# Will this change to a Trainium2 kernel pass its check?

The kernel runs 3 model parts in a row (qwen306, citri, f5) on the 8 cores of one Trainium2 chip. It is written with Tile and Bass and kept as a source tree under src/, which a build step joins into one file. The check builds it, runs it in the instruction-level simulator with the race detector on, and compares the outputs with a reference. The source before the change passes.

## The change

~~~diff
--- a/src/citri/output.py
+++ b/src/citri/output.py
@@ -2,23 +2,18 @@
 from src.common import kit
 from src.citri.config import CT
 from src.common.mm import turn_blocks
-from src.common.order import Section
 from src.qwen306 import late
 ACT = mybir.ActivationFunctionType
-def own_rows(k):
+def own_rows(k, s):
     nc, t, c, ar = k.nc, k.t, k.consts, k.arena
-    with Section(k, "own_rows") as s:
-        k.late.down(s, 0, 5)
-        k.late.down(s, 1, 3)
-        late.rows(k, s, 0, 64, 1)
-        turned = s.pe(turn_blocks(s, ar.bank16(6), [t["y1T"][:, i, :] for i in range(CT)]))
-        k.late.take(s, 0, 5)
-        k.late.take(s, 1, 3)
+    qwen = late.rows(k, s, 0, 64, 1)
+    turned = s.pe(turn_blocks(s, ar.bank16(6), [t["y1T"][:, i, :] for i in range(CT)]))
+    def take():
+        qwen()
         s.act.need(turned)
         m = s.act(nc.scalar.copy(t["y1all"][0:88, 0], ar.bank16(6)[0:88, 0:768]))
-        nc.scalar.preload_act_table(ACT.Exp)
         s.ends_at(m, t["y1all"], ar.psum[3])
-        s.ends_at(turned, t["y1T"], c.ident)
+    return take
 def rows(k):
     y = k.t["y1all"]
     return [(y[lo:hi], y[lo:hi, 0]) for lo, hi in ((0, 64), (72, 88))]
--- a/src/f5/attention.py
+++ b/src/f5/attention.py
@@ -1,6 +1,6 @@
 from concourse import mybir
 from src.common.mm import blocks, chain, cols, turn_blocks
-from src.common.norm import spread_rstd
+from src.common.norm import rstd_diagonal, spread
 from src.common.order import Section
 from src.common.warm import warm
 from src.f5.setup import scale_weights
@@ -11,27 +11,35 @@
     with Section(k, "f5_centre") as s:
         m = s.dve(nc.vector.scalar_tensor_tensor(out=f["hS"][:], in0=ar.bank(2)[:, 0:64].unsqueeze(1).to_broadcast([128, 6, 64]), scalar=-1.0, in1=k.t["y1T"][:, :, 0:64], op0=ALU.mult, op1=ALU.add))
         s.ends_at(m, f["hS"], ar.psum[1], k.t["y1T"])
-def norm(k):
+def norm(k, rows, fill):
     nc, f, ar = k.nc, k.f, k.arena
     with Section(k, "f5_norm") as s:
         k.late.project(s, "up", 2, 4)
         sq = s.act(nc.scalar.activation(f["sq"][:, 0:6, :], f["hS"][:], ACT.Square))
-        wide, m = spread_rstd(k, s, [f["sq"][:, i % 6, :] for i in range(KT)], [sq] * KT, 64, 1.0, EPS, 7, f["rs"], f["dg"])
+        rest = rstd_diagonal(k, s, [f["sq"][:, i % 6, :] for i in range(KT)], [sq] * KT, 64, 1.0, EPS, 7, f["rs"], f["dg"])
+        next(rest)
+        k.late.product(s, 2, 4)
+        take = rows(s)
+        wide, m = spread(k, s, f["dg"], 64, 7, next(rest))
         s.act.need(m)
         m = s.act(nc.scalar.copy(f["rsS"][:], wide))
         s.ends_at(m, f["rsS"], f["sq"], ar.psum[3], f["hS"])
-        k.late.product(s, 2, 4)
+        take()
+        nc.scalar.preload_act_table(ACT.Exp)
+        k.late.down(s, 0, 5)
+        k.late.take(s, 0, 5)
         marks = [s.dve(nc.vector.tensor_scalar(out=f["xb"][:, i, :], in0=k.t["y1T"][:, source(i), 0:64], scalar1=f["mb"][:, i : i + 1], scalar2=None, op0=ALU.add)) for i in range(KT)]
         s.ends_at(marks[-1], f["xb"], f["mb"], k.t["y1T"])
         s.ends_at(s.dve(nc.vector.memset(f["V"][:], 1.0)), f["V"])
         scale_weights(k, s)
+        s.sp.need(m)
+        k.stream.pump(s, fill)
 def qkv(k):
     with Section(k, "f5_qkv") as s:
         project_qkv(k, s)
 def project_qkv(k, s):
     nc, f, c, ar = k.nc, k.f, k.consts, k.arena
     item, loaded = k.stream.use(s, "fqkv")
-    warm(k, s, WARM["gather"], 5)
     s.pe.need(loaded)
     rstd = f["rsA"][:].rearrange("p r t -> p (r t)")
     biased, out = [], []
@@ -46,7 +54,7 @@
     def rope(j):
         s.pe.need(biased[j])
         m = s.pe(nc.tensor.matmul(ar.bank(3 + j), f["turn"][:], f["qb"][:, j, :], start=True, stop=True))
-        warm(k, s, WARM["turn"], 5)
+        k.late.down(s, 1, 7, ((1,), (2, 3))[j])
         s.dve.need(biased[j])
         a = s.dve(nc.vector.tensor_tensor(out=f["t1"][:, j, :], in0=f["qb"][:, j, :], in1=f["cosT"][:], op=ALU.mult))
         s.dve.need(m)
@@ -55,8 +63,8 @@
         out.append(s.dve(nc.vector.tensor_tensor(out=f["qkT"][:, j, :], in0=f["t1"][:, j, :], in1=f["t2"][:, j, :], op=ALU.add)))
     ready = [s.pe(project(j)) for j in range(3)]
     s.sp.need(ready[0])
-    k.stream.pump(s, "fdown1")
-    warm(k, s, WARM["turn"], 5)
+    k.stream.pump(s, "fdown0")
+    k.late.down(s, 1, 7, (0,))
     k.stream.free(s, "fqkv", ready[2])
     s.ends_at(ready[2], f["hA"])
     bias(0, ready[0], 1.0)
@@ -64,6 +72,7 @@
     rope(0)
     rope(1)
     read = bias(2, ready[2], 1.0)
+    k.late.take(s, 1, 7)
     s.ends_at(read, f["rsA"])
     s.ends_at(out[1], *(f[n] for n in ("t1", "t2", "turn", "cosT", "sinT", "qkT")), ar.psum[2])
     s.ends_at(biased[2], f["bias"], f["qn"], f["qb"])
@@ -172,7 +181,6 @@
         return self.out[last]
 def attention(k):
     with Section(k, "f5_attention") as s:
-        done = Columns(k, s).run()
-        s.sp.need(done)
-        k.stream.pump(s, "fdown3")
+        k.stream.pump(s, "fdown1")
+        Columns(k, s).run()
 
--- a/src/f5/config.py
+++ b/src/f5/config.py
@@ -5,7 +5,7 @@
 EPS = 1e-6
 SCALE = 0.125
 PARTS, WIDE = 4, 256
-WARM = {"square": 4, "gather": 8, "turn": 3, "fill": 3, "mix": 12}
+WARM = {"square": 4, "fill": 3, "mix": 12}
 SHIFT_A, SCALE_A, GATE_A, SHIFT_M, SCALE_M, GATE_M = range(6)
 def source(i):
     return i % 6
--- a/src/f5/mlp.py
+++ b/src/f5/mlp.py
@@ -32,6 +32,7 @@
             m = chain(s, cols(bank, i % 2, 64), [(cols(blocks(wo[r // 4][0].t, 4)[:, r % 4, :], i), f["mA"][:, r, :]) for r in range(KT)])
             if i == 0:
                 s.sp.need(s.pe(m))
+                k.stream.pump(s, "fdown3")
         last = s.pe(m)
         s.dve.need(last)
         for i in pair:
--- a/src/f5/plan.py
+++ b/src/f5/plan.py
@@ -63,5 +63,5 @@
     wo = [(f"fwo{j}", 4096, [(cut(4), rows(ins["f5_w_o"][512 * j : 512 * (j + 1), :]))]) for j in range(2)]
     up = [(f"fup{j}", 4096, [(cut(8), rows(ins["f5_w_up"][:, 512 * j : 512 * (j + 1)]))]) for j in range(4)]
     down = [(f"fdown{j}", 4096, [(cut(4), rows(ins["f5_w_down"][512 * j : 512 * (j + 1), :]))]) for j in range(4)]
-    return mod, [qkv, wo[0], up[0], wo[1], *up[1:], *down]
+    return mod, [qkv, *wo, *up, *down]
 
--- a/src/qwen306/late.py
+++ b/src/qwen306/late.py
@@ -40,10 +40,10 @@
         m = s.dve(self.k.nc.vector.scalar_tensor_tensor(out=hid[:, 4 * g : 4 * g + 4, :].rearrange("p k n -> p (k n)"), in0=self.sil(g)[:], scalar=0.5, in1=self.four(bank), op0=ALU.mult, op1=ALU.mult))
         s.ends_at(m, hid, self.sil(g), self.k.arena.psum[bank // 2])
         return m
-    def down(self, s, half, bank):
+    def down(self, s, half, bank, tiles=range(4)):
         k, hid = self.k, self.k.q["hidL"]
         items = [k.stream.use(s, f"down{j}")[0].t for j in range(HT // 4)]
-        for i in range(4):
+        for i in tiles:
             pairs = [(cols(blocks(items[kk // 4], 4)[:, kk % 4, :], 4 * half + i), hid[:, kk, :]) for kk in range(HT)]
             m = chain(s, cols(k.arena.bank(bank), i, N), pairs)
         m = self.mark(s, ("down", half), s.pe(m))
@@ -64,16 +64,18 @@
     s.pe.need(ready)
     wide = k.arena.bank16(bank)
     done = s.pe(turn_blocks(s, wide, [q["y0T"][:, kk, 0:hi] for kk in range(KT)]))
-    s.act.need(done)
-    for i, (c0, c1) in enumerate(PIECES):
-        m = s.act(nc.scalar.copy(q[f"y0all{i}"][lo:hi, 0], wide[lo:hi, c0:c1]))
-        s.ends_at(m, q[f"y0all{i}"])
     s.ends_at(done, q["y0T"], k.consts.ident)
-    s.ends_at(m, k.arena.psum[bank // 2])
+    def take():
+        s.act.need(done)
+        for i, (c0, c1) in enumerate(PIECES):
+            m = s.act(nc.scalar.copy(q[f"y0all{i}"][lo:hi, 0], wide[lo:hi, c0:c1]))
+            s.ends_at(m, q[f"y0all{i}"])
+        s.ends_at(m, k.arena.psum[bank // 2])
+    return take
 def finish(k):
     nc, q = k.nc, k.q
     with Section(k, "qwen_late") as s:
         m = s.dve(nc.vector.tensor_tensor(out=q["y0T"][:, :, EARLY:128], in0=q["xL"][:], in1=q["partRL"][:], op=ALU.add))
         s.ends_at(m, q["xL"], q["partRL"])
-        rows(k, s, 64, 128, 6, m)
+        rows(k, s, 64, 128, 6, m)()
 
--- a/src/schedule.py
+++ b/src/schedule.py
@@ -57,10 +57,9 @@
     mod = (f["mod"][:].rearrange("p (r f) -> p r f", r=8), f["modS"][:], "R p f -> S p R f")
     with exchange(k, t["parts"][:], mod[0], sems=2) as x:
         block(k, 0)
-        k.stream.fill("cdown12")
         sums(k, x)
         x.all_gather(mod, sem=1)
-    gate(k, 0, "fup1")
+    gate(k, 0, "fwo1")
     entry = [(f["hA"][:].rearrange("p r k t -> p r (k t)"), f["hS"][:].rearrange("p k t -> p (k t)"), "R p f -> S p R f"), (f["rsA"][:], f["rsS"][:], "R p f -> S p R f")]
     with exchange(k, t["parts"][:], *(out for out, _, _ in entry), sems=3) as x:
         block(k, 1)
@@ -68,9 +67,8 @@
         gate(k, 1, None, lambda s: setup.prepare(k, s), lambda s, i, ready: setup.mean(k, s, i, ready))
         f5_attention.centre(k)
         x.gather_each(entry[0], sem=1)
-        f5_attention.norm(k)
+        f5_attention.norm(k, lambda s: citri_output.own_rows(k, s), "fup3")
         x.gather_each(entry[1], sem=2, wait=True)
-        citri_output.own_rows(k)
 def f5(k):
     f, q, rows = k.f, k.q, (qwen_output.rows(k, 0, 64), citri_output.rows(k))
     with exchange(k, f["mA"][:], q["partRL"][:], *(out[:, 1:] for move in rows for out, _ in move), sems=5) as x:
~~~

## Review

The change moves the own_rows work into f5 norm, except down and take of half 1, which go to f5 qkv; it splits late.rows into the transposes and a take, and shifts where stream.pump is called. What does src/schedule.py show about the order of sections around gate, norm and the f5 calls?

~~~text
$ cat -n src/schedule.py | sed -n '1,80p'
1	from src.citri import output as citri_output
2	from src.citri import halo
3	from src.citri import plan as cplan
4	from src.citri.gate import gate
5	from src.citri.mix import block, sums
6	from src.common.arena import KEEP
7	from src.common.exchange import exchange
8	from src.common.kit import ACT, DVE, SP
9	from src.f5 import attention as f5_attention
10	from src.f5 import mlp as f5_mlp
11	from src.f5 import output as f5_output
12	from src.f5 import plan as fplan
13	from src.f5 import setup
14	from src.f5.config import PARTS
15	from src.qwen306 import late
16	from src.qwen306 import mlp as qmlp
17	from src.qwen306 import output as qwen_output
18	from src.qwen306 import plan as qplan
19	from src.qwen306.attention import Woven
20	from src.qwen306.oproj import own_x
21	from src.qwen306.start import start, vectors
22	def plans(k):
23	    plan = k.arena.plan
24	    k.q = plan(qplan.TABLE, "q") | plan(qplan.IN_RING, "q", 0)
25	    k.t = plan(cplan.TABLE, "c") | plan(cplan.IN_RING, "c", 0)
26	    k.f = plan(fplan.TABLE, "f") | plan(fplan.KEPT, "f", KEEP)
27	    blocks, (mod, rest) = cplan.loads(k.ins), fplan.loads(k.ins)
28	    k.stream.plan([*qplan.loads(k.ins), *blocks[0], *mod])
29	    k.stream.plan(blocks[1], cplan.PLACES)
30	    k.stream.plan(rest, fplan.PLACES)
31	    k.late = late.Late(k)
32	def run(k):
33	    plans(k)
34	    qwen(k)
35	    citri(k)
36	    f5(k)
37	def qwen(k):
38	    q = k.q
39	    start(k)
40	    k.rank(SP, ACT)
41	    own_x(k)
42	    k.stream.fill("up2")
43	    vectors(k)
44	    with exchange(k, q["mixRB"][:], q["mixRA"][:], sems=2) as x:
45	        Woven(k).run("cup01")
46	        for sem, half in enumerate("BA"):
47	            x.all_to_all([tuple(q[f"mix{side}{half}"][:].rearrange("p r h t -> p r (h t)") for side in "RS")], "R p S f -> S p R f", sem=sem)
48	    k.rank(DVE)
49	    qmlp.own_pass(k)
50	    with exchange(k, q["partR0"][:], q["partR1"][:], k.t["eA"][:], sems=3) as x:
51	        qmlp.partner_pass(k, x)
52	        qmlp.finish(k)
53	        k.stream.fill("cse1")
54	        halo.gather(k, x, 2)
55	def citri(k):
56	    t, f = k.t, k.f
57	    mod = (f["mod"][:].rearrange("p (r f) -> p r f", r=8), f["modS"][:], "R p f -> S p R f")
58	    with exchange(k, t["parts"][:], mod[0], sems=2) as x:
59	        block(k, 0)
60	        k.stream.fill("cdown12")
61	        sums(k, x)
62	        x.all_gather(mod, sem=1)
63	    gate(k, 0, "fup1")
64	    entry = [(f["hA"][:].rearrange("p r k t -> p r (k t)"), f["hS"][:].rearrange("p k t -> p (k t)"), "R p f -> S p R f"), (f["rsA"][:], f["rsS"][:], "R p f -> S p R f")]
65	    with exchange(k, t["parts"][:], *(out for out, _, _ in entry), sems=3) as x:
66	        block(k, 1)
67	        sums(k, x)
68	        gate(k, 1, None, lambda s: setup.prepare(k, s), lambda s, i, ready: setup.mean(k, s, i, ready))
69	        f5_attention.centre(k)
70	        x.gather_each(entry[0], sem=1)
71	        f5_attention.norm(k)
72	        x.gather_each(entry[1], sem=2, wait=True)
73	        citri_output.own_rows(k)
74	def f5(k):
75	    f, q, rows = k.f, k.q, (qwen_output.rows(k, 0, 64), citri_output.rows(k))
76	    with exchange(k, f["mA"][:], q["partRL"][:], *(out[:, 1:] for move in rows for out, _ in move), sems=5) as x:
77	        x.to_zero(*rows, sem=1, after=3)
78	        x.to_partner((q["partRL"][:], q["partSL"][:]), sem=4)
79	        f5_attention.qkv(k)
80	        qwen_output.store(k, "A")
~~~

src/schedule.py shows norm at line 71 inside the second citri exchange, own_rows at line 73 after the waiting gather, then the f5 exchange with to_zero at line 77, to_partner at line 78 and qkv at line 79. What do the methods of Late in src/qwen306/late.py mark, need and release?

~~~text
$ cat -n src/qwen306/late.py | sed -n '1,80p'
1	from concourse import mybir
2	from src.common.mm import blocks, chain, cols, turn_blocks
3	from src.common.order import Section
4	from src.qwen306.config import EARLY, HT, KT, LATE, PIECES
5	ALU, ACT = mybir.AluOpType, mybir.ActivationFunctionType
6	N = 2 * LATE
7	class Late:
8	    def __init__(self, k):
9	        self.k, self.marks = k, {}
10	    def mark(self, s, key, mark):
11	        self.marks[key] = s, mark
12	        return mark
13	    def need(self, s, lane, *keys):
14	        lane.need(*(m for of, m in map(self.marks.get, keys) if of is s))
15	    def four(self, bank):
16	        return self.k.arena.bank(bank)[:, 0 : 4 * N]
17	    def sil(self, g):
18	        return self.k.q[f"silL{g % 2}"]
19	    def project(self, s, name, g, bank):
20	        k, h = self.k, self.k.q["h2L"]
21	        item, loaded = k.stream.use(s, f"{name}{g}")
22	        s.pe.need(loaded)
23	        for i in range(4):
24	            m = chain(s, cols(k.arena.bank(bank), i, N), [(cols(blocks(item.t, KT)[:, kk, :], i), h[:, :, kk, :]) for kk in range(KT)])
25	        m = self.mark(s, (name, g), s.pe(m))
26	        k.stream.free(s, f"{name}{g}", m)
27	        s.ends_at(m, h)
28	        return m
29	    def silu(self, s, g, bank):
30	        nc, sil = self.k.nc, self.sil(g)
31	        self.need(s, s.act, ("gate", g))
32	        m = s.act(nc.scalar.activation(sil[:], self.four(bank), ACT.Tanh, scale=0.5))
33	        s.dve.need(m)
34	        m = self.mark(s, ("silu", g), s.dve(nc.vector.scalar_tensor_tensor(out=sil[:], in0=sil[:], scalar=1.0, in1=self.four(bank), op0=ALU.add, op1=ALU.mult)))
35	        s.ends_at(m, sil, self.k.arena.psum[bank // 2])
36	        return m
37	    def product(self, s, g, bank):
38	        hid = self.k.q["hidL"]
39	        self.need(s, s.dve, ("up", g), ("silu", g))
40	        m = s.dve(self.k.nc.vector.scalar_tensor_tensor(out=hid[:, 4 * g : 4 * g + 4, :].rearrange("p k n -> p (k n)"), in0=self.sil(g)[:], scalar=0.5, in1=self.four(bank), op0=ALU.mult, op1=ALU.mult))
41	        s.ends_at(m, hid, self.sil(g), self.k.arena.psum[bank // 2])
42	        return m
43	    def down(self, s, half, bank):
44	        k, hid = self.k, self.k.q["hidL"]
45	        items = [k.stream.use(s, f"down{j}")[0].t for j in range(HT // 4)]
46	        for i in range(4):
47	            pairs = [(cols(blocks(items[kk // 4], 4)[:, kk % 4, :], 4 * half + i), hid[:, kk, :]) for kk in range(HT)]
48	            m = chain(s, cols(k.arena.bank(bank), i, N), pairs)
49	        m = self.mark(s, ("down", half), s.pe(m))
50	        for j in range(HT // 4):
51	            k.stream.free(s, f"down{j}", m)
52	        s.ends_at(m, hid)
53	    def take(self, s, half, bank):
54	        nc, q, four = self.k.nc, self.k.q, slice(4 * half, 4 * half + 4)
55	        acc = self.four(bank).rearrange("p (k n) -> p k n", k=4)
56	        self.need(s, s.act, ("down", half))
57	        m = s.act(nc.scalar.copy(q["partSL"][:, four, :], acc[:, :, LATE:N]))
58	        s.ends_at(m, q["partSL"])
59	        s.dve.need(m)
60	        m = s.dve(nc.vector.tensor_tensor(out=q["xL"][:, four, :], in0=acc[:, :, 0:LATE], in1=q["xL"][:, four, :], op=ALU.add))
61	        s.ends_at(m, q["xL"], self.k.arena.psum[bank // 2])
62	def rows(k, s, lo, hi, bank, ready=None):
63	    nc, q = k.nc, k.q
64	    s.pe.need(ready)
65	    wide = k.arena.bank16(bank)
66	    done = s.pe(turn_blocks(s, wide, [q["y0T"][:, kk, 0:hi] for kk in range(KT)]))
67	    s.act.need(done)
68	    for i, (c0, c1) in enumerate(PIECES):
69	        m = s.act(nc.scalar.copy(q[f"y0all{i}"][lo:hi, 0], wide[lo:hi, c0:c1]))
70	        s.ends_at(m, q[f"y0all{i}"])
71	    s.ends_at(done, q["y0T"], k.consts.ident)
72	    s.ends_at(m, k.arena.psum[bank // 2])
73	def finish(k):
74	    nc, q = k.nc, k.q
75	    with Section(k, "qwen_late") as s:
76	        m = s.dve(nc.vector.tensor_tensor(out=q["y0T"][:, :, EARLY:128], in0=q["xL"][:], in1=q["partRL"][:], op=ALU.add))
77	        s.ends_at(m, q["xL"], q["partRL"])
78	        rows(k, s, 64, 128, 6, m)
~~~

The earlier lines show that partSL is written by take, which the change moves partly to f5_qkv, while src/schedule.py line 78 names partSL before qkv at line 79. Which lines of src name partSL, partRL, xL or hidL?

~~~text
$ grep -rnE 'partSL|partRL|"xL"|hidL|silL|"h2L"' src
src/schedule.py:76:    with exchange(k, f["mA"][:], q["partRL"][:], *(out[:, 1:] for move in rows for out, _ in move), sems=5) as x:
src/schedule.py:78:        x.to_partner((q["partRL"][:], q["partSL"][:]), sem=4)
src/qwen306/mlp.py:66:    with exchange(k, q["h2P"][:], q["h2L"][:, 1], sems=2) as x:
src/qwen306/mlp.py:76:                m = s.dve(nc.vector.tensor_tensor(out=q["h2L"][:, 0], in0=q["h2T"][:, :, EARLY:128], in1=q["rb"][:, EARLY:128].unsqueeze(1).to_broadcast([128, KT, 128 - EARLY]), op=ALU.mult))
src/qwen306/mlp.py:77:                s.ends_at(m, q["h2L"], q["h2T"])
src/qwen306/mlp.py:82:        x.to_partner((q["h2P"][:], q["h2S"][:]), (q["h2L"][:, 1], q["h2L"][:, 0]))
src/qwen306/mlp.py:102:        out = s.act(nc.scalar.copy(q["xL"][:], q["x2T"][:, :, EARLY:128]))
src/qwen306/mlp.py:103:        s.ends_at(out, q["xL"])
src/qwen306/plan.py:45:    "h2L": (22880, [P, 2, 8, LATE], BF16),
src/qwen306/plan.py:46:    "hidL": (24416, [P, 12, 2 * LATE], BF16),
src/qwen306/plan.py:47:    "silL0": (26720, [P, 8 * LATE], F32),
src/qwen306/plan.py:48:    "silL1": (28256, [P, 8 * LATE], F32),
src/qwen306/plan.py:49:    "xL": (6656, [P, 8, LATE], F32),
src/qwen306/plan.py:50:    "partSL": (49152, [P, 8, LATE], F32),
src/qwen306/plan.py:51:    "partRL": (50688, [P, 8, LATE], F32),
src/qwen306/late.py:18:        return self.k.q[f"silL{g % 2}"]
src/qwen306/late.py:20:        k, h = self.k, self.k.q["h2L"]
src/qwen306/late.py:38:        hid = self.k.q["hidL"]
src/qwen306/late.py:44:        k, hid = self.k, self.k.q["hidL"]
src/qwen306/late.py:57:        m = s.act(nc.scalar.copy(q["partSL"][:, four, :], acc[:, :, LATE:N]))
src/qwen306/late.py:58:        s.ends_at(m, q["partSL"])
src/qwen306/late.py:60:        m = s.dve(nc.vector.tensor_tensor(out=q["xL"][:, four, :], in0=acc[:, :, 0:LATE], in1=q["xL"][:, four, :], op=ALU.add))
src/qwen306/late.py:61:        s.ends_at(m, q["xL"], self.k.arena.psum[bank // 2])
src/qwen306/late.py:76:        m = s.dve(nc.vector.tensor_tensor(out=q["y0T"][:, :, EARLY:128], in0=q["xL"][:], in1=q["partRL"][:], op=ALU.add))
src/qwen306/late.py:77:        s.ends_at(m, q["xL"], q["partRL"])
~~~

When does src/common/exchange.py send a registered tensor, and what does it wait for?

~~~text
$ cat -n src/common/exchange.py | sed -n '1,80p'
1	from contextlib import contextmanager
2	from concourse import mybir
3	from concourse.replica_groups import CoreAddress, get_dma_mask_from_physical, logical_to_physical_core_id
4	ALL = [list(range(8))]
5	@contextmanager
6	def exchange(k, *outs, stream=None, sems=1):
7	    with k.tc.collective(replica_groups=ALL, shared_outs=list(outs), sems=sems, stream=stream, alternate_barrier_sems=True) as cc:
8	        yield Group(k, cc)
9	class Group:
10	    def __init__(self, k, cc):
11	        self.k, self.cc = k, cc
12	    def all_to_all(self, pairs, pattern, sem=0):
13	        inc = sum(self.cc.remote_dma_broadcast_einops(out, src, remote_sem=self.cc.sems[sem], rearrange=pattern) for out, src in pairs)
14	        self.cc.wait_inc(self.cc.sems[sem], inc, acquire=[out for out, _ in pairs])
15	    def all_gather(self, *moves, sem=0):
16	        inc = sum(self.cc.remote_dma_broadcast_einops(out, src, remote_sem=self.cc.sems[sem], repeat=pattern) for out, src, pattern in moves)
17	        self.cc.wait_inc(self.cc.sems[sem], inc, acquire=[out for out, _, _ in moves])
18	    def gather_each(self, *moves, sem=0, wait=False):
19	        for got, (out, src, pattern) in zip(self.cc.sems[sem:], moves):
20	            inc = self.cc.remote_dma_broadcast_einops(out, src, remote_sem=got, repeat=pattern)
21	            self.cc.wait_inc(got, inc, acquire=[out], block_collective=wait and out is moves[-1][0])
22	    def arms(self):
23	        for arm in self.k.tc.SwitchCoreId([mybir.EngineType.Pool]):
24	            rank, me = arm.logical % 8, arm.pa.phys
25	            def route(to, frm=me, arm=arm, rank=rank):
26	                phys = logical_to_physical_core_id(arm.logical - rank + to, arm.node_id_4)
27	                at = CoreAddress.from_physical(phys)
28	                return dict(pid=at.pnc, routing_id=at.rid, dma_engine_mask=get_dma_mask_from_physical(frm, phys))
29	            yield arm, rank, route
30	    def to_partner(self, *moves, sem=0):
31	        for _, rank, route in self.arms():
32	            way = route(rank ^ 1)
33	            for got, (out, src) in zip(self.cc.sems[sem:], moves):
34	                self.cc.remote_dma(out, src, remote_sem=got, **way)
35	            inc = way["dma_engine_mask"].bit_count()
36	        for got, (out, _) in zip(self.cc.sems[sem:], moves):
37	            self.cc.wait_inc(got, inc, acquire=[out])
38	    def enter_zero(self, *outs):
39	        for _, rank, _ in self.arms():
40	            if not rank:
41	                self.cc.wait_entry_barrier(synchronizes=list(outs))
42	    def to_zero(self, *moves, sem=0, after=None, entered=False):
43	        for arm, rank, route in self.arms():
44	            if not rank and not entered:
45	                self.cc.wait_entry_barrier(synchronizes=[out[:, 1:] for move in moves for out, _ in move])
46	            for got, move in zip(self.cc.sems[sem:], moves):
47	                if rank:
48	                    way = route(0)
49	                    sent = {} if after is None else dict(local_sem=self.cc.sems[after])
50	                    for out, src in move:
51	                        self.cc.remote_dma(out[:, rank], src, remote_sem=got, **way, **sent)
52	                    if sent:
53	                        self.cc.wait_inc(sent["local_sem"], len(move) * way["dma_engine_mask"].bit_count(), acquire_for_writing=[src for _, src in move], block_collective=True)
54	                else:
55	                    peers = [logical_to_physical_core_id(arm.logical + r, arm.node_id_4) for r in range(1, 8)]
56	                    inc = sum(route(0, frm=p)["dma_engine_mask"].bit_count() for p in peers)
57	                    self.cc.wait_inc(got, inc * len(move), acquire=[out[:, 1:] for out, _ in move])
~~~

The diff imports rstd_diagonal and spread from src/common/norm.py. At which instructions does the generator stop, and what do PE and DVE wait for?

~~~text
$ cat -n src/common/norm.py | sed -n '1,40p'
1	from concourse import mybir
2	from src.common.warm import warm
3	ALU = mybir.AluOpType
4	def mean_over_width(k, s, acc, tiles, ready):
5	    for i, t in enumerate(tiles):
6	        s.pe.need(ready[i * len(ready) // len(tiles)] if ready else None)
7	        m = k.nc.tensor.matmul(acc, k.consts.ones[:], t, start=i == 0, stop=i == len(tiles) - 1)
8	    return s.pe(m)
9	def rstd_diagonal(k, s, squares, ready, n, back, eps, bank, rs, diag, idle=0, spare=None):
10	    nc, c = k.nc, k.consts
11	    sums = k.arena.bank(bank)[0 : squares[0].shape[1], 0:1]
12	    for i, t in enumerate(squares):
13	        s.pe.need(ready[i])
14	        m = nc.tensor.matmul(sums, t, c.ones[:, 0:1], start=i == 0, stop=i == len(squares) - 1)
15	    m = s.pe(m)
16	    s.ends_at(m, c.ones)
17	    s.dve.need(m)
18	    warm(k, s, idle, spare)
19	    m = s.dve(nc.vector.tensor_scalar(out=rs[0:n, :], in0=sums[0:n, :], scalar1=back, scalar2=eps, op0=ALU.mult, op1=ALU.add))
20	    s.pool.need(m)
21	    m = s.pool(nc.gpsimd.tensor_tensor(out=rs[0:n, :], in0=rs[0:n, :], in1=c.minus_half[0:n, :], op=ALU.pow))
22	    s.ends_at(m, c.minus_half)
23	    yield m
24	    s.dve.need(m)
25	    m = s.dve(nc.vector.tensor_scalar(out=diag[0:n, 0:n], in0=c.ident32[0:n, 0:n], scalar1=rs[0:n, :], scalar2=None, op0=ALU.mult))
26	    s.ends_at(m, rs, c.ident32)
27	    yield m
28	def spread(k, s, diag, n, bank, ready):
29	    wide = k.arena.bank(bank)[:, 0:n]
30	    s.pe.need(ready)
31	    m = s.pe(k.nc.tensor.matmul(wide, k.consts.ones32[0:n, :], diag[0:n, 0:n], start=True, stop=True))
32	    s.ends_at(m, diag, k.consts.ones32, k.arena.psum[bank // 2])
33	    return wide, m
34	def spread_rstd(k, s, squares, ready, n, back, eps, bank, rs, diag, idle=0, spare=None):
35	    _, m = rstd_diagonal(k, s, squares, ready, n, back, eps, bank, rs, diag, idle, spare)
36	    return spread(k, s, diag, n, bank, m)
~~~

src/common/norm.py showed the diagonal on DVE behind product in the new order, so the PE wait in spread covers hidL. The change removes the fill of cdown12, whose place is given in src/citri/plan.py by PLACES. Where do the second block's loads and the t tiles lie?

~~~text
$ cat -n src/citri/plan.py | sed -n '1,80p'
1	from src.citri.config import EDGE
2	from src.common.arena import BF16, F32, P, WORK
3	TABLE = {
4	    "dg0": (53760, [P, 30, 128], BF16),
5	    "dg1": (61440, [P, 30, 128], BF16),
6	    "xc0": (4096, [P, 6, 96], BF16),
7	    **{f"y16{g}": (5248 + 576 * g, [P, 3, 96], BF16) for g in range(2)},
8	    "eS": (6400, [P, 2, EDGE], BF16),
9	    "eA": (49152, [P, 12, 2, EDGE], BF16),
10	    "pre0": (8576, [P, 4, 92], F32),
11	    "cen": (10784, [P, 6, 92], F32),
12	    "sq": (35328, [P, 6, 128], BF16),
13	    "pre1": (14112, [P, 4, 92], F32),
14	    "bias": (15616, [P, 12], F32),
15	    "mean": (15680, [P, 92], F32),
16	    "rstd": (10048, [P, 92], F32),
17	    "h": (70080, [P, 6, 94], BF16),
18	    "hid": (71264, [P, 12, 94], BF16),
19	    "yb": (16384, [P, 6, 92], F32),
20	    "x1": (18592, [P, 6, 92], F32),
21	    "lsb": (16064, [P, 2, 6], F32),
22	    "sums": (20800, [P, 12, 2], F32),
23	    "g1": (20896, [P, 6], F32),
24	    "g16": (20928, [P, 6], BF16),
25	    "cx0": (51648, [P, 3, 88], BF16),
26	    "cx1": (52192, [P, 3, 88], BF16),
27	    "cy0": (52736, [P, 3, 88], BF16),
28	    "cy1": (53280, [P, 3, 88], BF16),
29	    "part": (20992, [P, 6], F32),
30	    "parts": (21024, [P, 8, 6], F32),
31	    "pool": (21216, [P, 6], F32),
32	    "pool16": (21248, [P, 6], BF16),
33	    "z16": (21280, [P, 1], BF16),
34	    "gate": (21312, [P, 6], F32),
35	    "lsh": (21344, [P, 2, 6], F32),
36	    "rs": (21408, [P, 1], F32),
37	    "diag": (21440, [P, 92], F32),
38	    "y1T": (21824, [P, 6, 88], BF16),
39	}
40	IN_RING = {"y1all": (114688, [P, 8, 768], BF16)}
41	PLACES = {"cup10": WORK + 36864, "cup11": WORK + 43008, "cup12": 40960, "cdown10": 47104, "cse1": 53248, "cdown11": 114688, "cdown12": 120832}
42	def loads(ins):
43	    def cut(k):
44	        return lambda t: t[:, 0:3072].rearrange("p (k n) -> p k n", k=k)
45	    def rows(w):
46	        return w.rearrange("(k p) n -> p k n", p=P)
47	    def block(b):
48	        for j in range(3):
49	            yield f"cup{b}{j}", 3072, [(cut(6), rows(ins[f"citri_w_up{b}"][:, 512 * j : 512 * (j + 1)]))]
50	        for j in range(3):
51	            yield f"cdown{b}{j}", 3072, [(cut(4), rows(ins[f"citri_w_down{b}"][512 * j : 512 * (j + 1), :]))]
52	        yield f"cse{b}", 1344, [
53	            (lambda t: t[:, 0:576].rearrange("p (k n) -> p k n", k=6), rows(ins[f"citri_w_sq{b}"])),
54	            (lambda t: t[0:96, 576:1344], ins[f"citri_w_ex{b}"][:, :]),
55	        ]
56	    up0, up1, up2, down0, down1, down2, se = block(1)
57	    return list(block(0)), [up0, up1, up2, down0, se, down1, down2]
~~~

src/schedule.py line 78 sends partSL through to_partner before qkv at line 79, while the change writes half of partSL in qkv. Which library lines define remote_dma and acquire_for_writing?

~~~text
$ grep -rnE 'def remote_dma|acquire_for_writing|def wait_inc|def collective\b|def tile_critical|def wait_entry_barrier|block_collective' lib/concourse
(library or docs, not printed)
~~~

The earlier lines of src/schedule.py ended at line 80. Which calls follow inside the f5 exchange, and does any other to_partner or send of partSL appear after qkv?

~~~text
$ cat -n src/schedule.py | sed -n '74,110p'
74	def f5(k):
75	    f, q, rows = k.f, k.q, (qwen_output.rows(k, 0, 64), citri_output.rows(k))
76	    with exchange(k, f["mA"][:], q["partRL"][:], *(out[:, 1:] for move in rows for out, _ in move), sems=5) as x:
77	        x.to_zero(*rows, sem=1, after=3)
78	        x.to_partner((q["partRL"][:], q["partSL"][:]), sem=4)
79	        f5_attention.qkv(k)
80	        qwen_output.store(k, "A")
81	        citri_output.store(k)
82	        f5_attention.attention(k)
83	        x.all_to_all([(f["mA"][:], f["mS"][:])], "R p S t -> S p R t")
84	    late.finish(k)
85	    parts, rows = [(f[f"y2all{i}"][:], f[f"y2all{i}"][:, 0]) for i in range(PARTS)], qwen_output.rows(k, 64, 128)
86	    with exchange(k, *(out[:, 1:] for out, _ in (*parts, *rows)), stream="out", sems=PARTS + 1) as x:
87	        x.enter_zero(*(out[:, 1:] for out, _ in (*parts, *rows)))
88	        x.to_zero(rows, sem=PARTS, entered=True)
89	        f5_mlp.mlp(k)
90	        qwen_output.store(k, "B")
91	        x.to_zero(*([part] for part in parts), entered=True)
92	    f5_output.store(k)
~~~

src/schedule.py shows line 78 as the single to_partner in the f5 exchange, traced before qkv at line 79. The library grep pointed to lib/concourse/tile.py from 1108 for remote_dma. How does the library register the read of the source, and when does the transfer get triggered?

~~~text
$ cat -n lib/concourse/tile.py | sed -n '1100,1145p'
(library or docs, not printed)
~~~

The send is traced ahead of qkv, so line 78 likely sends the half of partSL that qkv has not yet written. The printed tables put eA at 49152 in src/citri/plan.py, over partSL at the same offset in src/qwen306/plan.py. How large are EDGE and LATE, which fix how far those tensors overlap?

~~~text
$ grep -rnE 'EDGE|LATE\b.*=|EARLY.*=|PIECES =' src
src/citri/config.py:12:EDGE = 52
src/citri/plan.py:1:from src.citri.config import EDGE
src/citri/plan.py:8:    "eS": (6400, [P, 2, EDGE], BF16),
src/citri/plan.py:9:    "eA": (49152, [P, 12, 2, EDGE], BF16),
src/citri/halo.py:3:from src.citri.config import EDGE
src/citri/halo.py:28:    apart = 4 * EDGE - 24
src/citri/halo.py:30:        src = flat[:, bass.ds(k.rank(kit.DVE) * (2 * EDGE) + (EDGE * ab + 24), 2 * apart)]
src/qwen306/config.py:10:EARLY, LATE = 80, 48
src/qwen306/config.py:13:PIECES = (0, 384), (384, 768), (768, 1024)
src/qwen306/mlp.py:53:        return chain(s, cols(k.arena.bank(bank), m8 - c0, EARLY), pairs, [ready[kk // 4] for kk in range(k0, k1)], first=not k0, more=k1 < HT)
src/qwen306/mlp.py:74:                    m = s.dve(nc.vector.tensor_tensor(out=q["h2S"][:, b : b + 4, :], in0=q["h2T"][:, b : b + 4, 0:EARLY], in1=q["rb"][:, 0:EARLY].unsqueeze(1).to_broadcast([128, 4, EARLY]), op=ALU.mult))
src/qwen306/mlp.py:76:                m = s.dve(nc.vector.tensor_tensor(out=q["h2L"][:, 0], in0=q["h2T"][:, :, EARLY:128], in1=q["rb"][:, EARLY:128].unsqueeze(1).to_broadcast([128, KT, 128 - EARLY]), op=ALU.mult))
src/qwen306/mlp.py:112:            acc = ar.bank(bank)[:, 0 : EARLY * (c1 - c0)].rearrange("p (k n) -> p k n", n=EARLY)
src/qwen306/mlp.py:116:            y.append(s.dve(nc.vector.tensor_tensor(out=q["y0T"][:, c0:c1, 0:EARLY], in0=acc, in1=q["x2T"][:, c0:c1, 0:EARLY], op=ALU.add)))
src/qwen306/attention.py:6:EARLY = 3
src/qwen306/late.py:60:        m = s.dve(nc.vector.tensor_tensor(out=q["xL"][:, four, :], in0=acc[:, :, 0:LATE], in1=q["xL"][:, four, :], op=ALU.add))
src/qwen306/late.py:76:        m = s.dve(nc.vector.tensor_tensor(out=q["y0T"][:, :, EARLY:128], in0=q["xL"][:], in1=q["partRL"][:], op=ALU.add))
~~~

EDGE is 52 and LATE is 48; eA holds 12*2*52*2 = 2496 bytes from 49152, so it covers 49152 to 51648, the whole of partSL, whose second half lies at 49920 to 50688. The read of partSL would happen after eA was written there. What do the pages say the simulator or the race detector reports for a read of bytes that another tensor wrote?

~~~text
$ grep -rnE '[Uu]ninitiali|overwritten by|clobber|another (tile|tensor)' docs
(library or docs, not printed)
~~~

The grep in docs pointed to docs/trainium-docs/programming-models/02-tile.md lines 63 and 64. What does the page rule for a tile read after another tensor on its bytes was written, and does the build or the simulator report it?

~~~text
$ cat -n docs/trainium-docs/programming-models/02-tile.md | sed -n '50,90p'
(library or docs, not printed)
~~~

Open is whether the check reports the early send of partSL at the read or only in the outputs.

## Verdict

1. The change moves own_rows into f5_norm and splits Late.down and Late.take: half 0 runs in f5_norm, half 1 in f5_qkv on bank 7.
2. hidL: product now stands on DVE between the two next(rest) steps. The diagonal (norm.py line 25) follows it on DVE, and spread (line 30) makes PE wait for that mark before down.
3. partSL: before, both takes stood in own_rows, ahead of to_partner (schedule.py line 78). Now take(s, 1, 7) stands in qkv (line 79), after the send. The send is traced ahead of that take, so it likely reads partSL[:, 4:8] too early.
4. Those bytes, 49920 to 50688, lie inside eA (49152, 2496 bytes), so the send reads another tensor's data. This weighs most and likely fires. Whether the simulator reports ownership at the read or only wrong values follows stays open; the former is likely.

Forecast: bad read.

## The check

~~~text
tile_stack_qwen306_citri_f5.py: 34 modules, 2100 lines
E   concourse.bass_interp.WorkerFailure: Worker process crashed during simulation: 1 (exit code 1), 4 (exit code 1)
E   Worker 1 raised RuntimeError: Attempt to read data for sbuf tensor timed_kernel/q_partSL_169 (id: 80) accessed memory that's potentially conflicting with
E     - timed_kernel/c_eA_182 (debug: Some(OpDebugInfo(OpDebugInfoData { op_name: None, tensorizer_id: None, filename: Some("tile_stack_qwen306_citri_f5.py"), lineno: Some(24), bass_funcname: Some("common_arena__Arena.at"), kernel_name: Some("test_tile_stack_qwen306_citri_f5:timed_kernel"), 
E    [len(self.mem_ids) = 214]
E   caused by RuntimeError: in instruction I-9491: OpDebugInfo(OpDebugInfoData { op_name: None, tensorizer_id: None, filename: Some("tile_stack_qwen306_citri_f5.py"), lineno: Some(760), bass_funcname: Some("common_exchange__Group.to_partner"), kernel_name: Some("test_tile_stack_qwen306_citri_f5:timed_kernel"), 
E   (The other workers' errors are in this exception's `raised`, and on stderr.)
1 failed
~~~

## Finding the cause

The run answered the open question: the check stopped at the read of partSL in to_partner, on bytes last written through eA. What do the lines of the changed src/schedule.py around the f5 exchange now read, so that the send can be placed behind the section that fills partSL?

~~~text
$ cat -n src/schedule.py | sed -n '60,90p'
60	        sums(k, x)
61	        x.all_gather(mod, sem=1)
62	    gate(k, 0, "fwo1")
63	    entry = [(f["hA"][:].rearrange("p r k t -> p r (k t)"), f["hS"][:].rearrange("p k t -> p (k t)"), "R p f -> S p R f"), (f["rsA"][:], f["rsS"][:], "R p f -> S p R f")]
64	    with exchange(k, t["parts"][:], *(out for out, _, _ in entry), sems=3) as x:
65	        block(k, 1)
66	        sums(k, x)
67	        gate(k, 1, None, lambda s: setup.prepare(k, s), lambda s, i, ready: setup.mean(k, s, i, ready))
68	        f5_attention.centre(k)
69	        x.gather_each(entry[0], sem=1)
70	        f5_attention.norm(k, lambda s: citri_output.own_rows(k, s), "fup3")
71	        x.gather_each(entry[1], sem=2, wait=True)
72	def f5(k):
73	    f, q, rows = k.f, k.q, (qwen_output.rows(k, 0, 64), citri_output.rows(k))
74	    with exchange(k, f["mA"][:], q["partRL"][:], *(out[:, 1:] for move in rows for out, _ in move), sems=5) as x:
75	        x.to_zero(*rows, sem=1, after=3)
76	        x.to_partner((q["partRL"][:], q["partSL"][:]), sem=4)
77	        f5_attention.qkv(k)
78	        qwen_output.store(k, "A")
79	        citri_output.store(k)
80	        f5_attention.attention(k)
81	        x.all_to_all([(f["mA"][:], f["mS"][:])], "R p S t -> S p R t")
82	    late.finish(k)
83	    parts, rows = [(f[f"y2all{i}"][:], f[f"y2all{i}"][:, 0]) for i in range(PARTS)], qwen_output.rows(k, 64, 128)
84	    with exchange(k, *(out[:, 1:] for out, _ in (*parts, *rows)), stream="out", sems=PARTS + 1) as x:
85	        x.enter_zero(*(out[:, 1:] for out, _ in (*parts, *rows)))
86	        x.to_zero(rows, sem=PARTS, entered=True)
87	        f5_mlp.mlp(k)
88	        qwen_output.store(k, "B")
89	        x.to_zero(*([part] for part in parts), entered=True)
90	    f5_output.store(k)
~~~

The message gives a read through to_partner but does not show the second half of the take in f5_qkv. Where in the changed src/f5/attention.py do take for half 0 and half 1 stand, and does any line between write partSL in another way?

~~~text
$ cat -n src/f5/attention.py | sed -n '14,80p'
14	def norm(k, rows, fill):
15	    nc, f, ar = k.nc, k.f, k.arena
16	    with Section(k, "f5_norm") as s:
17	        k.late.project(s, "up", 2, 4)
18	        sq = s.act(nc.scalar.activation(f["sq"][:, 0:6, :], f["hS"][:], ACT.Square))
19	        rest = rstd_diagonal(k, s, [f["sq"][:, i % 6, :] for i in range(KT)], [sq] * KT, 64, 1.0, EPS, 7, f["rs"], f["dg"])
20	        next(rest)
21	        k.late.product(s, 2, 4)
22	        take = rows(s)
23	        wide, m = spread(k, s, f["dg"], 64, 7, next(rest))
24	        s.act.need(m)
25	        m = s.act(nc.scalar.copy(f["rsS"][:], wide))
26	        s.ends_at(m, f["rsS"], f["sq"], ar.psum[3], f["hS"])
27	        take()
28	        nc.scalar.preload_act_table(ACT.Exp)
29	        k.late.down(s, 0, 5)
30	        k.late.take(s, 0, 5)
31	        marks = [s.dve(nc.vector.tensor_scalar(out=f["xb"][:, i, :], in0=k.t["y1T"][:, source(i), 0:64], scalar1=f["mb"][:, i : i + 1], scalar2=None, op0=ALU.add)) for i in range(KT)]
32	        s.ends_at(marks[-1], f["xb"], f["mb"], k.t["y1T"])
33	        s.ends_at(s.dve(nc.vector.memset(f["V"][:], 1.0)), f["V"])
34	        scale_weights(k, s)
35	        s.sp.need(m)
36	        k.stream.pump(s, fill)
37	def qkv(k):
38	    with Section(k, "f5_qkv") as s:
39	        project_qkv(k, s)
40	def project_qkv(k, s):
41	    nc, f, c, ar = k.nc, k.f, k.consts, k.arena
42	    item, loaded = k.stream.use(s, "fqkv")
43	    s.pe.need(loaded)
44	    rstd = f["rsA"][:].rearrange("p r t -> p (r t)")
45	    biased, out = [], []
46	    def project(j):
47	        return chain(s, ar.bank(j), [(cols(blocks(item.t, KT)[:, kk, :], j), f["hA"][:, :, kk, :]) for kk in range(6)])
48	    def bias(j, m, scale):
49	        s.dve.need(m)
50	        n = s.dve(nc.vector.tensor_tensor(out=f["qn"][:, j, :], in0=ar.bank(j), in1=rstd, op=ALU.mult))
51	        s.act.need(n)
52	        biased.append(s.act(nc.scalar.activation(f["qb"][:, j, :], f["qn"][:, j, :], ACT.Identity, bias=f["bias"][:, j : j + 1], scale=scale)))
53	        return n
54	    def rope(j):
55	        s.pe.need(biased[j])
56	        m = s.pe(nc.tensor.matmul(ar.bank(3 + j), f["turn"][:], f["qb"][:, j, :], start=True, stop=True))
57	        k.late.down(s, 1, 7, ((1,), (2, 3))[j])
58	        s.dve.need(biased[j])
59	        a = s.dve(nc.vector.tensor_tensor(out=f["t1"][:, j, :], in0=f["qb"][:, j, :], in1=f["cosT"][:], op=ALU.mult))
60	        s.dve.need(m)
61	        b = s.dve(nc.vector.tensor_tensor(out=f["t2"][:, j, :], in0=ar.bank(3 + j), in1=f["sinT"][:], op=ALU.mult))
62	        s.dve.need(a, b)
63	        out.append(s.dve(nc.vector.tensor_tensor(out=f["qkT"][:, j, :], in0=f["t1"][:, j, :], in1=f["t2"][:, j, :], op=ALU.add)))
64	    ready = [s.pe(project(j)) for j in range(3)]
65	    s.sp.need(ready[0])
66	    k.stream.pump(s, "fdown0")
67	    k.late.down(s, 1, 7, (0,))
68	    k.stream.free(s, "fqkv", ready[2])
69	    s.ends_at(ready[2], f["hA"])
70	    bias(0, ready[0], 1.0)
71	    bias(1, ready[1], SCALE)
72	    rope(0)
73	    rope(1)
74	    read = bias(2, ready[2], 1.0)
75	    k.late.take(s, 1, 7)
76	    s.ends_at(read, f["rsA"])
77	    s.ends_at(out[1], *(f[n] for n in ("t1", "t2", "turn", "cosT", "sinT", "qkT")), ar.psum[2])
78	    s.ends_at(biased[2], f["bias"], f["qn"], f["qb"])
79	    s.ends_at(read, ar.psum[0], ar.psum[1])
80	class Columns:
~~~

The send would move behind qkv on Pool, where a Pool instruction in a section between could hold it. Which lines of src use the Pool lane or nc.gpsimd?

~~~text
$ grep -rnE 'gpsimd|s\.pool|EngineType\.Pool' src
src/qwen306/qkv.py:67:        s.pool.need(a)
src/qwen306/qkv.py:68:        a = s.pool(nc.gpsimd.tensor_scalar(out=col(self.ex), in0=col(self.ssx), scalar1=1.0 / D, scalar2=EPS, op0=ALU.mult, op1=ALU.add))
src/qwen306/qkv.py:69:        s.pool.need(a)
src/qwen306/qkv.py:70:        self.ee[i] = s.pool(nc.gpsimd.tensor_scalar(out=col(self.eex), in0=col(self.ex), scalar1=EPS, scalar2=None, op0=ALU.mult))
src/qwen306/qkv.py:71:        self.rstd[i] = s.pool(nc.gpsimd.tensor_tensor(out=col(self.rx), in0=col(self.ex), in1=self.k.consts.minus_half[:], op=ALU.pow))
src/qwen306/qkv.py:115:        s.pool.need(sums, self.ee.get(i))
src/qwen306/qkv.py:116:        m = s.pool(nc.gpsimd.tensor_scalar(out=r, in0=r, scalar1=1.0 / HEAD, scalar2=self.eex[:, i : i + 1], op0=ALU.mult, op1=ALU.add))
src/qwen306/qkv.py:117:        s.pool.need(m)
src/qwen306/qkv.py:118:        s.pool.need(s.pool(nc.gpsimd.tensor_tensor(out=r, in0=r, in1=self.k.consts.minus_half[:].to_broadcast([128, 3]), op=ALU.pow)))
src/qwen306/qkv.py:119:        self.head_r[i] = s.pool(nc.gpsimd.tensor_scalar(out=r[:, 2:3], in0=r[:, 2:3], scalar1=SCALE, scalar2=None, op0=ALU.mult))
src/common/norm.py:20:    s.pool.need(m)
src/common/norm.py:21:    m = s.pool(nc.gpsimd.tensor_tensor(out=rs[0:n, :], in0=rs[0:n, :], in1=c.minus_half[0:n, :], op=ALU.pow))
src/common/order.py:23:        self.pool = Lane(nc.gpsimd, kit.sems["pool"])
src/common/consts.py:25:        s.pool.need(filled)
src/common/consts.py:27:            m = s.pool(nc.gpsimd.affine_select(out=t[:], in_=t[:], pattern=[[-1, P]], compare_op=keep, fill=fill, base=0, channel_multiplier=1))
src/common/exchange.py:23:        for arm in self.k.tc.SwitchCoreId([mybir.EngineType.Pool]):
src/f5/setup.py:11:    a = s.pool(nc.gpsimd.memset(f["turn"][:], 0.0))
src/f5/setup.py:12:    b = s.pool(nc.gpsimd.memset(f["spread"][:], 0.0))
src/f5/setup.py:13:    s.pool.need(a, b)
src/f5/setup.py:16:        turn = s.pool(nc.gpsimd.affine_select(out=half, in_=half, pattern=[[-2, 64]], compare_op=ALU.not_equal, fill=fill, base=odd - 1, channel_multiplier=1))
src/f5/setup.py:18:    spread = s.pool(nc.gpsimd.affine_select(out=wide, in_=wide, pattern=[[0, 2], [-1, 32], [0, 2]], compare_op=ALU.not_equal, fill=1.0, base=0, channel_multiplier=1))
~~~

The reads show the send at line 76 of src/schedule.py, ahead of qkv at line 77, and take of half 1 at line 75 of src/f5/attention.py; no Pool lane line was listed there. The patch sets the send behind qkv in the same exchange. Does the check then find all of partSL written, and what does it report?

The message names a read of q_partSL in to_partner on bytes last written through c_eA. The change moved take of half 1 from own_rows, which stood before the f5 exchange, to f5_qkv (src/f5/attention.py line 75), where it writes partSL[:, 4:8]; take of half 0 stays earlier, in f5_norm (line 30). The send at src/schedule.py line 76 was left ahead of qkv at line 77. The send is traced ahead of the take of half 1, so it reads the whole of partSL with only half 0 written. Half 1, at 49920 to 50688, still holds eA, which starts at 49152 and has 2496 bytes.

~~~diff
--- a/src/schedule.py
+++ b/src/schedule.py
@@ -73,8 +73,8 @@
     f, q, rows = k.f, k.q, (qwen_output.rows(k, 0, 64), citri_output.rows(k))
     with exchange(k, f["mA"][:], q["partRL"][:], *(out[:, 1:] for move in rows for out, _ in move), sems=5) as x:
         x.to_zero(*rows, sem=1, after=3)
+        f5_attention.qkv(k)
         x.to_partner((q["partRL"][:], q["partSL"][:]), sem=4)
-        f5_attention.qkv(k)
         qwen_output.store(k, "A")
         citri_output.store(k)
         f5_attention.attention(k)
~~~

The kernel likely passes. The send now follows f5_qkv, whose section releases partSL at the ACT copy of half 1, so both halves are written when Pool sends them. late.finish still reads partRL behind the announced arrival, so no new wait should close a cycle.

~~~text
tile_stack_qwen306_citri_f5.py: 34 modules, 2100 lines
Relative error of output 0 in the simulator: 3.097e-03
Relative error of output 1 in the simulator: 3.607e-03
Relative error of output 2 in the simulator: 4.466e-03
1 passed
~~~

The fix was run again with one part left out at a time (lines of the changed kernel):
- src/schedule.py:76: needed; without it: E   concourse.bass_interp.WorkerFailure: Worker process crashed during simulation: 1 (exit code 1), 2 (exit code 1), 3 (exit code 1), 4 (exit code 1), 5 (exit code 1), 6 (exit code 1), 7 (exit code 1)
- src/schedule.py:77: needed; without it: E   concourse.bass_interp.WorkerRaceCondition: Worker process crashed during simulation: 1 (exit code 1), 2 (exit code 1), 3 (exit code 1), 4 (exit code 1), 5 (exit code 1), 6 (exit code 1), 7 (exit c

## Why

The change moved Late.take of half 1 from own_rows, which src/schedule.py called before the f5 exchange, into f5_qkv (src/f5/attention.py line 75). In the changed src/schedule.py, to_partner at line 76 sends the whole of partSL ahead of qkv at line 77. The first run stopped in to_partner: a read of q_partSL met bytes potentially conflicting with c_eA. By the tables eA, 2496 bytes from 49152, spans partSL, and half 1, at 49920 to 50688, had no take before the send; the message does not name the half. Swapping those two lines alone made the kernel pass, which bears out this order as the cause. In these runs, the kernel passed with one take of each half, both traced before to_partner, and failed with that of half 1 traced only after it.

Read before the verdict: src/schedule.py:1-80, src/qwen306/late.py:1-80, src/common/exchange.py:1-80, src/common/norm.py:1-40, src/citri/plan.py:1-80, src/schedule.py:74-110, lib/concourse/tile.py:1100-1145, docs/trainium-docs/programming-models/02-tile.md:50-90.
